# Will this change to a Trainium2 kernel pass its check?

The kernel runs 3 model parts in a row (gemma1b, dsv2, olmo1) on the 8 cores of one Trainium2 chip. It is written with Tile and Bass and kept as a source tree under src/, which a build step joins into one file. The check builds it, runs it in the instruction-level simulator with the race detector on, and compares the outputs with a reference. The source before the change passes.

## The change

~~~diff
--- a/src/common/stream.py
+++ b/src/common/stream.py
@@ -17,6 +17,11 @@
             for t in pause:
                 self.tc.nc.gpsimd.wait_ge(s.pool.sem, s.pool.n)
                 s.pool.up(self.tc.nc.gpsimd.memset(t[:], 0.0))
+            self._tick(self.tc.nc.gpsimd, "left")
+    def arrival(self, lanes, tensor, scratch):
+        with lanes.section("arrival", [tensor, scratch]) as s:
+            got = s.pool.up(self.tc.nc.gpsimd.tensor_copy(scratch[0:1, 0:1], tensor[0:1, 0, 0, 0:1]))
+            self.tc.nc.gpsimd.wait_ge(s.pool.sem, got)
             self._tick(self.tc.nc.gpsimd, "left")
     def gate(self, ahead=False):
         name = "pace" if ahead else self.last
--- a/src/dsv2/attn_out.py
+++ b/src/dsv2/attn_out.py
@@ -13,7 +13,7 @@
         pe, act, dve = s.pe, s.act, s.dve
         s.warm()
         for i, sums in enumerate(parts):
-            full = ffn.fold(nc, pe, c.ident, b[7][:, n * t * i : n * t * (i + 1)], lambda r: sums[:, r, :, :])
+            full = ffn.fold(nc, pe, c.ident, b[7][:, n * t * i : n * t * (i + 1)], lambda r: sums[:, r, :, :], env.stream.tick if second and i else None)
         y = b[7][:, : TILES * t].rearrange("p (n t) -> p n t", n=TILES)
         nc.vector.wait_ge(pe.sem, full)
         for first, last in ((0, G), (G, TILES)):
--- a/src/dsv2/ffn.py
+++ b/src/dsv2/ffn.py
@@ -1,5 +1,5 @@
 from src.common import ffn
-from src.common.consts import ACT
+from src.common.consts import ACT, ALU
 from src.dsv2.config import FIRST, HIDDEN_ROWS, OWN, SPLIT, TILES
 TILES_ROWS = list(enumerate(HIDDEN_ROWS))
 def prepare(env, *tensors):
@@ -8,12 +8,12 @@
 def prepare_lower(env, m):
     for t in (m.down0, m.down1):
         env.nc.gpsimd.memset(t[:, 5, :], 0.0)
-def _lift(nc, s, m, banks, tiles, hid, moving, columns, act):
+def _lift(nc, s, m, banks, tiles, hid, moving, columns):
     return ffn.lift(
         nc, s, banks, tiles, TILES,
         *(lambda i, k, w=w: w[k // 8][:, 684 * (k % 8) + 128 * i : 684 * (k % 8) + 128 * i + 128] for w in ((m.gate0, m.gate1), (m.up0, m.up1))),
         moving,
-        ACT.Silu, act, lambda i: hid[: HIDDEN_ROWS[i], i, :], columns,
+        ACT.Silu, lambda i: m.act[:, i, :], lambda i: hid[: HIDDEN_ROWS[i], i, :], columns,
     )
 def _lower(nc, s, m, banks, outs, hid, out, ready, columns):
     ffn.lower(
@@ -24,11 +24,33 @@
     )
 def lift(env, m):
     nc, b = env.nc, env.banks
-    with env.lanes.section("dsv2.lift", [m.ha, m.gate0, m.gate1, m.up0, m.up1, m.act, m.hida, m.hidb, *b[:6]]) as s:
+    n, last_rows = 8 * FIRST, HIDDEN_ROWS[-1]
+    with env.lanes.section("dsv2.lift", [m.ha, m.gate0, m.gate1, m.up0, m.up1, m.act, m.hida, m.hidb, *b[:7]]) as s:
+        pe, act, dve = s.pe, s.act, s.dve
         nc.vector.memset(m.hida[:, 5, :], 0.0)
-        clear = s.dve.up(nc.vector.memset(m.hidb[:, 5, :], 0.0))
-        nc.vector.wait_ge(s.dve.sem, clear)
-        _lift(nc, s, m, b[0:6], TILES_ROWS, m.hida, lambda k: m.ha[:, k, :], 8 * FIRST, lambda i: m.act[:, i // 2, 104 * (i % 2) :])
+        clear = dve.up(nc.vector.memset(m.hidb[:, 5, :], 0.0))
+        tiles = range(len(HIDDEN_ROWS))
+        def products(into, i, halves, w):
+            for k in range(8 * halves.start, 8 * halves.stop):
+                stationary = w[k // 8][:, 684 * (k % 8) + 128 * i : 684 * (k % 8) + 128 * i + 128]
+                last = nc.tensor.matmul(into, stationary, m.ha[:, k, :], start=k == 0, stop=k == TILES - 1)
+            return last
+        for i in tiles:
+            last = products(b[0][:, n * i : n * i + n], i, slice(0, 2), (m.gate0, m.gate1))
+        gates = pe.up(last)
+        for i in tiles:
+            products(b[1 + i][:, :n], i, slice(0, 1), (m.up0, m.up1))
+        ups = [pe.up(products(b[1 + i][:, :n], i, slice(1, 2), (m.up0, m.up1))) for i in tiles]
+        nc.scalar.wait_ge(pe.sem, gates)
+        lit = m.act[:].rearrange("p a b -> p (a b)")
+        nc.scalar.activation(lit[:, : 5 * n], b[0][:, : 5 * n], ACT.Silu)
+        done = act.up(nc.scalar.activation(lit[:last_rows, 5 * n : 6 * n], b[0][:last_rows, 5 * n : 6 * n], ACT.Silu))
+        nc.vector.wait_ge(act.sem, done)
+        nc.vector.wait_ge(dve.sem, clear)
+        for i in tiles:
+            rows = HIDDEN_ROWS[i]
+            nc.vector.wait_ge(pe.sem, ups[i])
+            dve.up(nc.vector.tensor_tensor(m.hida[:rows, i, :], lit[:rows, n * i : n * i + n], b[1 + i][:rows, :n], ALU.mult))
 def lower(env, m):
     nc, b = env.nc, env.banks
     with env.lanes.section("dsv2.lower", [m.hida, m.down0, m.down1, m.parta, *b[3:7]]) as s:
@@ -41,7 +63,7 @@
 def lift_piece(env, m, first, last):
     nc, b = env.nc, env.banks
     with env.lanes.section("dsv2.lift", [m.hb, m.gate0, m.gate1, m.up0, m.up1, m.act, m.hidb, *b[5 : 5 + min(3, last - first)]]) as s:
-        _lift(nc, s, m, b[5:8], TILES_ROWS[first:last], m.hidb, lambda k: m.hb[:, k, :], 8 * (OWN - FIRST), lambda i: m.act[:, i, :])
+        _lift(nc, s, m, b[5:8], TILES_ROWS[first:last], m.hidb, lambda k: m.hb[:, k, :], 8 * (OWN - FIRST))
 def lower_piece(env, m, first, last):
     nc, b = env.nc, env.banks
     half = first // SPLIT
--- a/src/dsv2/fold.py
+++ b/src/dsv2/fold.py
@@ -10,7 +10,7 @@
         nc.vector.wait_ge(s.pe.sem, full)
         s.dve.up(nc.vector.tensor_tensor(m.y1t[:, tiles, a:z], y, m.x1[:, tiles, a:z], ALU.add))
 def first(env, m):
-    _run(env, m, "dsv2.fold", m.sumsa, slice(0, TILES), 0, FIRST, env.banks[7])
+    _run(env, m, "dsv2.fold", m.sumsa, slice(0, TILES), 0, FIRST, env.banks[5])
 def second(env, m, half):
     tiles = slice(SPLIT * half, SPLIT * half + SPLIT)
     _run(env, m, "dsv2.fold", (m.sumsb0, m.sumsb1)[half], tiles, FIRST, OWN, env.banks[half])
--- a/src/gemma1b/fold.py
+++ b/src/gemma1b/fold.py
@@ -2,29 +2,36 @@
 from src.common.consts import ALU, gain
 from src.gemma1b.config import FIRST, OWN, SPLIT, TILES
 def run(env, m, second, out):
-    nc, lanes, c, b = env.nc, env.lanes, env.c, env.banks
+    start(env, m, second)
+    finish(env, m, second, out)
+def _view(m, second):
     a, z = (FIRST, OWN) if second else (0, FIRST)
-    t, x1 = z - a, m.x1b if second else m.x1
+    return z - a, m.fsq[:, :, : z - a], m.fold[:, :, : z - a]
+def start(env, m, second):
+    nc, c, bank = env.nc, env.c, env.banks[7]
+    t, sq, yg = _view(m, second)
     parts = [(0, TILES, m.sumsb)] if second else [(0, SPLIT, m.sumsa0), (SPLIT, TILES, m.sumsa1)]
-    uses = [*(sums for _, _, sums in parts), m.fold, m.fsq, m.rs, x1, out, c.ident, c.ones, c.gain, c.eps, b[7], b[6]]
-    with lanes.section("gemma.fold", uses) as s:
+    with env.lanes.section("gemma.fold", [*(sums for _, _, sums in parts), m.fold, m.fsq, c.ident, c.gain, bank]) as s:
         s.warm()
-        pe, act, dve = s.pe, s.act, s.dve
         for first, last, sums in parts:
-            full = ffn.fold(nc, pe, c.ident, b[7][:, first * t : last * t], lambda r: sums[:, r, :, :], None if second or first else env.stream.tick)
-        y = b[7][:, : TILES * t].rearrange("p (n t) -> p n t", n=TILES)
-        sq, yg = m.fsq[:, :, :t], m.fold[:, :, :t]
-        nc.scalar.wait_ge(pe.sem, full)
-        got = act.up(norms.squares(nc, sq, y))
-        nc.tensor.wait_ge(act.sem, got)
-        total = pe.up(norms.total(nc, c.ones, b[6][:, :t], lambda k: m.fsq[:, k, :t], TILES))
-        nc.vector.wait_ge(act.sem, got)
-        gained = dve.up(nc.vector.tensor_tensor(yg, y, norms.over_tokens(gain(c, "gemma1b_g_m2"), t), ALU.mult))
-        root = norms.root(nc, s, m.rs[:, :t], b[6][:, :t], c.eps[:, 0:1], (pe, total))
-        nc.vector.wait_ge(act.sem, root)
-        nc.vector.wait_ge(dve.sem, gained)
-        scaled = dve.up(nc.vector.tensor_tensor(yg, yg, norms.over_tiles(m.rs[:, :t], TILES), ALU.mult))
-        nc.vector.wait_ge(dve.sem, scaled)
-        dst = out[:, :, a:z] if out is c.y0t else out[:]
-        s.free(dve, dve.up(nc.vector.tensor_tensor(dst, yg, x1[:], ALU.add)), out)
+            full = ffn.fold(nc, s.pe, c.ident, bank[:, first * t : last * t], lambda r: sums[:, r, :, :])
+        y = bank[:, : TILES * t].rearrange("p (n t) -> p n t", n=TILES)
+        nc.scalar.wait_ge(s.pe.sem, full)
+        got = s.act.up(norms.squares(nc, sq, y))
+        s.free(s.act, got, m.fsq)
+        nc.vector.wait_ge(s.act.sem, got)
+        s.dve.up(nc.vector.tensor_tensor(yg, y, norms.over_tokens(gain(c, "gemma1b_g_m2"), t), ALU.mult))
+def finish(env, m, second, out):
+    nc, c, bank = env.nc, env.c, env.banks[6]
+    t, sq, yg = _view(m, second)
+    x1 = m.x1b if second else m.x1
+    with env.lanes.section("gemma.folded", [m.fold, m.fsq, m.rs2, x1, out, c.ones, c.eps, bank]) as s:
+        s.warm()
+        total = s.pe.up(norms.total(nc, c.ones, bank[:, :t], lambda k: sq[:, k, :], TILES))
+        root = norms.root(nc, s, m.rs2[:, :t], bank[:, :t], c.eps[:, 0:1], (s.pe, total))
+        nc.vector.wait_ge(s.act.sem, root)
+        scaled = s.dve.up(nc.vector.tensor_tensor(yg, yg, norms.over_tiles(m.rs2[:, :t], TILES), ALU.mult))
+        nc.vector.wait_ge(s.dve.sem, scaled)
+        dst = out[:, :, FIRST:] if out is c.y0t else out[:]
+        s.free(s.dve, s.dve.up(nc.vector.tensor_tensor(dst, yg, x1[:], ALU.add)), out)
 
--- a/src/gemma1b/plan.py
+++ b/src/gemma1b/plan.py
@@ -29,6 +29,7 @@
     "qsq": (A + 18240, [128, 2, 192], BF16),
     "rq": (A + 19008, [128, 2], F32),
     "rs2": (A + 19072, [128, 48], F32),
+    "arrived": (A + 19040, [128, 1], BF16),
     "pause": (W + 79744, [128, 1024], BF16),
     "qt": (A + 19776, [128, 2, 192], BF16),
     "sm": (A + 20544, [128, 2, 384], F32),
--- a/src/olmo1/entry.py
+++ b/src/olmo1/entry.py
@@ -1,26 +1,27 @@
 from src.common import norms
 from src.common.consts import ALU, gain
 from src.olmo1.config import OWN, TILES, WIDTH
-def run(env, m, x):
-    nc, lanes, c, b = env.nc, env.lanes, env.c, env.banks
-    uses = [x, m.mean, m.cen, m.cg, m.sq, m.rs, m.h, c.ones, c.gain, c.eps, b[6], b[7]]
-    with lanes.section("olmo.entry", uses) as s:
+def start(env, m, x):
+    nc, c, bank = env.nc, env.c, env.banks[6]
+    with env.lanes.section("olmo.centre", [x, m.mean, m.cen, m.cg, m.sq, c.ones, c.gain, bank]) as s:
+        pe, act, dve = s.pe, s.act, s.dve
         s.warm()
-        pe, act, dve = s.pe, s.act, s.dve
         mine = x[:, :, :OWN]
-        total = pe.up(norms.total(nc, c.ones, b[6][:, :OWN], lambda k: x[:, k, :OWN], TILES))
+        total = pe.up(norms.total(nc, c.ones, bank[:, :OWN], lambda k: x[:, k, :OWN], TILES))
         nc.vector.wait_ge(pe.sem, total)
-        mean = dve.up(nc.vector.tensor_scalar(m.mean[:], b[6][:, :OWN], -1.0 / WIDTH, None, ALU.mult))
+        mean = dve.up(nc.vector.tensor_scalar(m.mean[:], bank[:, :OWN], -1.0 / WIDTH, None, ALU.mult))
         nc.vector.wait_ge(dve.sem, mean)
         cen = dve.up(nc.vector.tensor_tensor(m.cen[:], mine, norms.over_tiles(m.mean[:], TILES), ALU.add))
         nc.scalar.wait_ge(dve.sem, cen)
-        sq = act.up(norms.squares(nc, m.sq[:], m.cen[:]))
+        s.free(act, act.up(norms.squares(nc, m.sq[:], m.cen[:])), m.sq)
         nc.vector.wait_ge(dve.sem, cen)
-        cg = dve.up(nc.vector.tensor_tensor(m.cg[:], m.cen[:], norms.over_tokens(gain(c, "olmo1_g_a"), OWN), ALU.mult))
-        nc.tensor.wait_ge(act.sem, sq)
-        total = pe.up(norms.total(nc, c.ones, b[7][:, :OWN], lambda k: m.sq[:, k, :], TILES))
-        root = norms.root(nc, s, m.rs[:, :OWN], b[7][:, :OWN], c.eps[:, 2:3], (pe, total))
-        nc.vector.wait_ge(act.sem, root)
-        nc.vector.wait_ge(dve.sem, cg)
-        dve.up(nc.vector.tensor_tensor(m.h[:], m.cg[:], norms.over_tiles(m.rs[:, :OWN], TILES), ALU.mult))
+        s.free(dve, dve.up(nc.vector.tensor_tensor(m.cg[:], m.cen[:], norms.over_tokens(gain(c, "olmo1_g_a"), OWN), ALU.mult)), m.cg)
+def finish(env, m):
+    nc, c, bank = env.nc, env.c, env.banks[7]
+    with env.lanes.section("olmo.entry", [m.cg, m.sq, m.rs, m.h, c.ones, c.eps, bank]) as s:
+        s.warm()
+        total = s.pe.up(norms.total(nc, c.ones, bank[:, :OWN], lambda k: m.sq[:, k, :], TILES))
+        root = norms.root(nc, s, m.rs[:, :OWN], bank[:, :OWN], c.eps[:, 2:3], (s.pe, total))
+        nc.vector.wait_ge(s.act.sem, root)
+        s.dve.up(nc.vector.tensor_tensor(m.h[:], m.cg[:], norms.over_tiles(m.rs[:, :OWN], TILES), ALU.mult))
 
--- a/src/olmo1/plan.py
+++ b/src/olmo1/plan.py
@@ -7,12 +7,12 @@
     "wv": (W + 138752, [128, 16, 256], BF16),
     "wo0": (W + 112384, [128, 8, 256], BF16),
     "wo1": (W + 146944, [128, 8, 256], BF16),
-    "mean": (A + 11520, [128, 6], F32),
-    "cen": (A + 11552, [128, 16, 6], F32),
-    "cg": (A + 11936, [128, 16, 6], F32),
-    "sq": (A + 12320, [128, 16, 6], BF16),
-    "rs": (A + 12512, [128, 8], F32),
-    "h": (A + 12544, [128, 16, 6], BF16),
+    "mean": (A + 3264, [128, 6], F32),
+    "cen": (A + 2496, [128, 16, 6], F32),
+    "cg": (A + 2880, [128, 16, 6], F32),
+    "sq": (A + 20320, [128, 16, 6], BF16),
+    "rs": (A + 20704, [128, 8], F32),
+    "h": (A + 20512, [128, 16, 6], BF16),
     "hall": (A + 13280, [128, 8, 16, 6], BF16),
     "qk": (A + 14816, [128, 192], BF16),
     "turned": (A + 15200, [128, 192], F32),
--- a/src/schedule.py
+++ b/src/schedule.py
@@ -90,7 +90,7 @@
     stream.gate()
     down0, down1 = g_layer.lower_loads(env, g)
     more = d_layer.attention_loads(env, d)
-    stream.run((down0, [more["w_kv"]], down1, more["w_o"]))
+    stream.run((down0, [more["w_kv"]], down1, [more["w_q"]]))
     d_ffn.prepare(env, d.gate0, d.gate1, d.up0)
     d_keys.prepare(env, d)
     g_ffn.first(env, g, d_layer.folding(env, d, d.wkv, lambda i: [i]))
@@ -103,9 +103,10 @@
         stream.sent(env.lanes)
         stream.gate()
         more = d_layer.attention_loads(env, d)
-        stream.batch(more["w_q"])
+        stream.run(([more["w_lift"]], more["w_o"]))
         d_layer.pack_kv(env, d)
-        g_ffn.lift_piece(env, g, 0, 3)
+        g_ffn.lift_piece(env, g, 0, 3, other=d_layer.folding(env, d, d.wq, lambda i: ((0, 1, 2, 3), (4, 5, 6), (7, 8))[i]))
+        d_layer.pack_q(env, d)
         nc.scalar.preload_act_table_set(LOG_EXP)
         g_fold.run(env, g, False, d.y0a)
         r.gather(2, d.y0a[:, :FOLDED, :])
@@ -114,10 +115,9 @@
         r.gather(4, d.lat[:])
         stream.sent(env.lanes, [g.pause])
         stream.gate()
-        stream.run([load] for load in (more["w_lift"], *lifts[:3]))
+        stream.run([load] for load in lifts[:3])
         nc.scalar.preload_act_table_set(GELU)
-        g_ffn.lift_piece(env, g, 3, 7, banks=(3, 4, 0), other=d_layer.folding(env, d, d.wq, lambda i: ((0, 1, 2), (3, 4), (5, 6), (7, 8))[i]))
-        d_layer.pack_q(env, d)
+        g_ffn.lift_piece(env, g, 3, 7, banks=(3, 4, 0))
         d_ffn.prepare(env, d.up1)
         d_ffn.prepare_lower(env, d)
         nc.scalar.preload_act_table_set(LOG_EXP)
@@ -138,16 +138,15 @@
         r.scatter(1, d.part0[:])
         d_mix.products(env, d, 1)
         r.scatter(2, d.part1[:])
-        stream.sent(env.lanes)
-        stream.gate()
-        stream.batch(d_layer.lift_loads(env, d)[3])
         d_attn_out.run(env, d, False)
         r.gather(3, d.h2a[:])
         g_ffn.lower_piece(env, g, 0, 9)
         d_attn_out.run(env, d, True)
+        stream.gate()
+        stream.batch(d_layer.lift_loads(env, d)[3])
         r.gather(4, d.h2b[:])
         r.scatter(5, g.partb[:])
-        stream.sent(env.lanes, [g.pause])
+        stream.arrival(env.lanes, d.hall2b, g.arrived)
         env.nc.scalar.preload_act_table_set(SILU)
 def dsv2_ffn(env, d, o):
     stream = env.stream
@@ -159,6 +158,7 @@
     d_ffn.lift(env, d)
     d_ffn.pack_more(env, d)
     d_ffn.lift_piece(env, d, 0, 2)
+    d_ffn.lift_piece(env, d, 2, 4)
     d_ffn.lower(env, d)
 def tail(env, g, d, o, outs):
     nc, tc = env.nc, env.tc
@@ -166,23 +166,22 @@
     into = [d.sumsa[:], o.hall[:], o.mixall[:], d.sumsb0[:], d.sumsb1[:], o.res[:], y0[:], d.rows0[:], d.rows1[:], o.rows[:]]
     with Round(tc, into) as r:
         r.scatter(0, d.parta[:])
-        d_ffn.lift_piece(env, d, 2, 4)
+        d_ffn.lift_piece(env, d, 4, 6)
         nc.scalar.preload_act_table_set(LOG_EXP)
-        g_fold.run(env, g, True, env.c.y0t)
+        g_fold.start(env, g, True)
         d_fold.first(env, d)
-        o_entry.run(env, o, d.y1t)
+        o_cache.run(env, o, 0)
+        o_entry.start(env, o, d.y1t)
+        o_cache.run(env, o, 1, banks=(3, 4, 5))
+        o_entry.finish(env, o)
         r.gather(1, o.h[:])
         r.scatter(5, d.y1t[:, :, 0:6].rearrange("p (s n) t -> p s n t", s=8))
-        nc.scalar.preload_act_table_set(SILU)
+        o_cache.run(env, o, 2)
+        g_fold.finish(env, g, True, env.c.y0t)
+        o_cache.run(env, o, 3, banks=(3, 4, 5))
         g_output.rows(env, g)
         g_output.own(env, g, y0)
         r.to_rank0(6, g.nat[:48, :], g_output.place(y0))
-        for tile in range(4, 6):
-            o_cache.run(env, o, tile - 4)
-            d_ffn.lift_piece(env, d, tile, tile + 1)
-        nc.scalar.preload_act_table_set(LOG_EXP)
-        o_cache.run(env, o, 2, banks=(6, 7, 3))
-        o_cache.run(env, o, 3, banks=(4, 3, 0))
         d_ffn.lower_piece(env, d, 0, 8)
         r.scatter(3, d.partb0[:])
         o_token.run(env, o)
~~~

## Review

What do the stages of src/schedule.py from dsv2_out to the tail work on before the change?

~~~text
$ cat -n src/schedule.py | sed -n '132,211p'
132	def dsv2_out(env, d, g, o):
133	    stream = env.stream
134	    with Round(env.tc, [d.sumsx[:], d.sums0[:], d.sums1[:], d.hall2a[:], d.hall2b[:], g.sumsb[:]]) as r:
135	        d_mix.start(env, d)
136	        r.scatter(0, d.partx[:])
137	        d_mix.products(env, d, 0)
138	        r.scatter(1, d.part0[:])
139	        d_mix.products(env, d, 1)
140	        r.scatter(2, d.part1[:])
141	        stream.sent(env.lanes)
142	        stream.gate()
143	        stream.batch(d_layer.lift_loads(env, d)[3])
144	        d_attn_out.run(env, d, False)
145	        r.gather(3, d.h2a[:])
146	        g_ffn.lower_piece(env, g, 0, 9)
147	        d_attn_out.run(env, d, True)
148	        r.gather(4, d.h2b[:])
149	        r.scatter(5, g.partb[:])
150	        stream.sent(env.lanes, [g.pause])
151	        env.nc.scalar.preload_act_table_set(SILU)
152	def dsv2_ffn(env, d, o):
153	    stream = env.stream
154	    stream.gate()
155	    stream.run(d_layer.lower_loads(env, d))
156	    more = o_layer.loads(env, o)
157	    for loads in (more["k"][:2], more["k"][2:], more["qkv"][:1], more["qkv"][1:], more["v"], more["wo"]):
158	        stream.batch(*loads)
159	    d_ffn.lift(env, d)
160	    d_ffn.pack_more(env, d)
161	    d_ffn.lift_piece(env, d, 0, 2)
162	    d_ffn.lower(env, d)
163	def tail(env, g, d, o, outs):
164	    nc, tc = env.nc, env.tc
165	    y0 = g_output.buffer(env)
166	    into = [d.sumsa[:], o.hall[:], o.mixall[:], d.sumsb0[:], d.sumsb1[:], o.res[:], y0[:], d.rows0[:], d.rows1[:], o.rows[:]]
167	    with Round(tc, into) as r:
168	        r.scatter(0, d.parta[:])
169	        d_ffn.lift_piece(env, d, 2, 4)
170	        nc.scalar.preload_act_table_set(LOG_EXP)
171	        g_fold.run(env, g, True, env.c.y0t)
172	        d_fold.first(env, d)
173	        o_entry.run(env, o, d.y1t)
174	        r.gather(1, o.h[:])
175	        r.scatter(5, d.y1t[:, :, 0:6].rearrange("p (s n) t -> p s n t", s=8))
176	        nc.scalar.preload_act_table_set(SILU)
177	        g_output.rows(env, g)
178	        g_output.own(env, g, y0)
179	        r.to_rank0(6, g.nat[:48, :], g_output.place(y0))
180	        for tile in range(4, 6):
181	            o_cache.run(env, o, tile - 4)
182	            d_ffn.lift_piece(env, d, tile, tile + 1)
183	        nc.scalar.preload_act_table_set(LOG_EXP)
184	        o_cache.run(env, o, 2, banks=(6, 7, 3))
185	        o_cache.run(env, o, 3, banks=(4, 3, 0))
186	        d_ffn.lower_piece(env, d, 0, 8)
187	        r.scatter(3, d.partb0[:])
188	        o_token.run(env, o)
189	        o_scores.products(env, o)
190	        o_scores.weights(env, o)
191	        d_ffn.lower_piece(env, d, 8, 16)
192	        r.scatter(4, d.partb1[:])
193	        o_scores.flip(env, o)
194	        o_mix.run(env, o)
195	        r.gather(2, o.mix[:])
196	        on_rank0(tc, lambda: g_output.store(env, y0, outs[0], after=r.last_send()))
197	        d_fold.second(env, d, 0)
198	        d_output.rows(env, d, 0)
199	        r.to_rank0(7, d.nat0[:32, :], d_output.place(d.rows0))
200	        on_rank0(tc, lambda: d_output.store(env, d, 0, outs[1]))
201	        d_fold.second(env, d, 1)
202	        d_output.rows(env, d, 1)
203	        r.to_rank0(8, d.nat1[:32, :], d_output.place(d.rows1))
204	        o_output.project(env, o)
205	        r.to_rank0(9, o.y[:48, :], o_output.place(o.rows))
206	        on_rank0(tc, lambda: (d_output.store(env, d, 1, outs[1]), o_output.store(env, o, outs[2])))
~~~

The lines of src/schedule.py showed stream.sent and stream.gate in pairs. What do sent, gate, tick, run and batch in src/common/stream.py wait for and raise?

~~~text
$ cat -n src/common/stream.py | sed -n '1,70p'
1	class Stream:
2	    DEPTH = 8
3	    def __init__(self, tc):
4	        self.tc, self.turn = tc, 0
5	        self.sems = [tc.alloc_semaphore(f"stream{i}") for i in range(self.DEPTH)]
6	        self.lines = {name: tc.alloc_semaphore(name) for name in ("pace", "left")}
7	        self.counts, self.last, self.need = dict.fromkeys(self.lines, 0), "pace", None
8	    def tick(self):
9	        self._tick(self.tc.nc.tensor, "pace")
10	    def _tick(self, engine, name):
11	        engine.nop().then_inc(self.lines[name], 1)
12	        self.counts[name] += 1
13	        self.last = name
14	    def sent(self, lanes, pause=()):
15	        with lanes.section("sent", list(pause[:1])) as s:
16	            s.pool.up(self.tc.nc.gpsimd.nop())
17	            for t in pause:
18	                self.tc.nc.gpsimd.wait_ge(s.pool.sem, s.pool.n)
19	                s.pool.up(self.tc.nc.gpsimd.memset(t[:], 0.0))
20	            self._tick(self.tc.nc.gpsimd, "left")
21	    def gate(self, ahead=False):
22	        name = "pace" if ahead else self.last
23	        self.need = self.lines[name], self.counts[name] + ahead
24	    def batch(self, *loads, queue=None):
25	        queue = queue or self.tc.nc.sync
26	        sem = self.sems[self.turn % self.DEPTH]
27	        loads = list(loads)
28	        tensors = list({id(load[0]): load[0] for load in loads}.values())
29	        with self.tc.tile_critical(name=f"load{self.turn}", done={(sem, 16 * len(loads)): [t[:] for t in tensors]}):
30	            if self.need:
31	                queue.wait_ge(*self.need)
32	                self.need = None
33	            for tensor, source, *dst in loads:
34	                queue.dma_start(dst[0] if dst else tensor[:], source).then_inc(sem, 16)
35	        self.turn += 1
36	    def run(self, batches):
37	        for loads in batches:
38	            self.batch(*loads)
39	def pieces(tensor, source, cuts, dst=None):
40	    dst = tensor[:] if dst is None else dst
41	    edges = [0, *cuts, source.shape[1]]
42	    return [(tensor, source[:, a:z, :], dst[:, a:z, :]) for a, z in zip(edges, edges[1:])]
~~~

The lines of src/schedule.py showed the olmo and gemma stages taking tiles from o and g, and the olmo entry also taking d.y1t. Where does src/olmo1/plan.py place the tiles?

~~~text
$ cat -n src/olmo1/plan.py | sed -n '1,70p'
1	from src.common.arena import BF16, F32, WEIGHT as W, WORK as A
2	TABLE = {
3	    **{f"k{i}": (W + 71424 + 6144 * i, [128, 24, 128], BF16) for i in range(4)},
4	    "v": (W + 46848, [128, 96, 128], BF16),
5	    "wq": (W + 96000, [128, 16, 256], BF16),
6	    "wk": (W + 104192, [128, 16, 256], BF16),
7	    "wv": (W + 138752, [128, 16, 256], BF16),
8	    "wo0": (W + 112384, [128, 8, 256], BF16),
9	    "wo1": (W + 146944, [128, 8, 256], BF16),
10	    "mean": (A + 11520, [128, 6], F32),
11	    "cen": (A + 11552, [128, 16, 6], F32),
12	    "cg": (A + 11936, [128, 16, 6], F32),
13	    "sq": (A + 12320, [128, 16, 6], BF16),
14	    "rs": (A + 12512, [128, 8], F32),
15	    "h": (A + 12544, [128, 16, 6], BF16),
16	    "hall": (A + 13280, [128, 8, 16, 6], BF16),
17	    "qk": (A + 14816, [128, 192], BF16),
18	    "turned": (A + 15200, [128, 192], F32),
19	    "qr": (A + 15968, [128, 192], BF16),
20	    "vt": (A + 16352, [128, 96], F32),
21	    "prod": (A + 16736, [128, 96], F32),
22	    "s": (A + 17120, [128, 96], F32),
23	    "st": (A + 17504, [128, 16], F32),
24	    "p": (A + 17568, [128, 128], BF16),
25	    "inv": (A + 17824, [128, 96], F32),
26	    "pt": (A + 18336, [128, 96], BF16),
27	    "new": (A + 18528, [128, 128], F32),
28	    "t": (A + 19040, [128, 96], F32),
29	    "mix": (A + 19424, [128, 2, 48], BF16),
30	    "mixall": (A + 52256, [128, 8, 2, 48], BF16),
31	    "res": (A + 30400, [128, 8, 2, 6], BF16),
32	    "yt": (A + 30592, [128, 96], BF16),
33	    "rows": (A + 7424, [128, 2048], BF16),
34	    "y": (A + 31296, [128, 256], BF16),
35	}
~~~

The lines of src/schedule.py did not show any placement of memory. Where does src/gemma1b/plan.py place rs2, rq, qt, fsq, fold and the neighbours of the new tile arrived?

~~~text
$ cat -n src/gemma1b/plan.py | sed -n '1,80p'
1	from src.common.arena import BF16, CONST, F32, WEIGHT as W, WORK as A
2	TABLE = {
3	    "wk": (W, [128, 9, 256], BF16),
4	    "wv": (W + 4608, [128, 9, 256], BF16),
5	    "wq": (W + 9216, [128, 9, 256], BF16),
6	    "wo": (W + 13824, [128, 2, 1152], BF16),
7	    "gate": (W + 22080, [128, 9, 864], BF16),
8	    "up0": (W + 37632, [128, 7, 864], BF16),
9	    "up1": (W + 49728, [128, 2, 864], BF16),
10	    "down0": (W + 53184, [128, 7, 640], BF16),
11	    "down1": (W + 62144, [128, 7, 512], BF16),
12	    "xo": (A, [128, 1152], BF16),
13	    "xt": (A + 2304, [128, 9, 48], F32),
14	    "sq": (A + 4032, [128, 9, 48], BF16),
15	    "xg": (A + 4896, [128, 9, 48], F32),
16	    "rs": (A + 49600, [128, 48], F32),
17	    "kprod": (A + 6624, [128, 4, 48], F32),
18	    "ksq": (A + 7392, [128, 2, 48], BF16),
19	    "krs": (A + 7584, [128, 48], F32),
20	    "kvo": (A + 7776, [128, 4, 48], BF16),
21	    "kvall": (A + 8160, [128, 8, 4, 48], BF16),
22	    "xgo": (A + 11232, [128, 9, 48], BF16),
23	    "xq": (W + 69312, [128, 2, 1152], BF16),
24	    "sqq": (W + 73920, [128, 9, 192], BF16),
25	    "xgq": (A + 20544, [128, 9, 192], BF16),
26	    "vt": (A + 47008, [128, 2, 384], BF16),
27	    "v": (A + 43168, [128, 3, 256], BF16),
28	    "qprod": (A + 15168, [128, 4, 192], F32),
29	    "qsq": (A + 18240, [128, 2, 192], BF16),
30	    "rq": (A + 19008, [128, 2], F32),
31	    "rs2": (A + 19072, [128, 48], F32),
32	    "pause": (W + 79744, [128, 1024], BF16),
33	    "qt": (A + 19776, [128, 2, 192], BF16),
34	    "sm": (A + 20544, [128, 2, 384], F32),
35	    "p": (A + 23616, [128, 2, 384], BF16),
36	    "inv": (A + 25152, [128, 192], F32),
37	    "qraw": (A + 25920, [128, 2, 192], F32),
38	    "kraw": (A + 27456, [128, 2, 48], F32),
39	    "pt": (A + 28224, [128, 3, 192], BF16),
40	    "st": (A + 29376, [128, 16], F32),
41	    "mix": (A + 29440, [128, 2, 192], BF16),
42	    "yhead0": (A + 15168, [128, 8, 5, 24], BF16),
43	    "yhead1": (A + 17088, [128, 8, 4, 24], BF16),
44	    "ysums0": (A + 49792, [128, 8, 5, 24], BF16),
45	    "ysums1": (A + 51712, [128, 8, 4, 24], BF16),
46	    "t": (A + 30208, [128, 9, 48], F32),
47	    "h20": (A + 31936, [128, 5, 32], BF16),
48	    "h21": (A + 32256, [128, 4, 32], BF16),
49	    "h2c": (A + 32512, [128, 9, 16], BF16),
50	    "x1": (A + 45280, [128, 9, 32], F32),
51	    "x1b": (CONST + 1920, [128, 9, 16], F32),
52	    "hall0": (A + 32800, [128, 8, 5, 32], BF16),
53	    "hall1": (A + 35360, [128, 8, 4, 32], BF16),
54	    "hallc": (A + 37408, [128, 8, 9, 16], BF16),
55	    "act": (A, [128, 3, 256], F32),
56	    "hida": (A + 3072, [128, 7, 256], BF16),
57	    "hidb": (A + 52096, [128, 7, 128], BF16),
58	    "parta0": (A + 6912, [128, 8, 5, 32], BF16),
59	    "parta1": (A + 9472, [128, 8, 4, 32], BF16),
60	    "partb": (A, [128, 8, 9, 16], BF16),
61	    "sumsa0": (A + 20544, [128, 8, 5, 32], BF16),
62	    "sumsa1": (A + 23104, [128, 8, 4, 32], BF16),
63	    "sumsb": (A + 49792, [128, 8, 9, 16], BF16),
64	    "fold": (A + 11520, [128, 9, 32], F32),
65	    "fsq": (A + 12672, [128, 9, 32], BF16),
66	    "nat": (A + 20736, [128, 1152], BF16),
67	}
~~~

The diff and the plans gave the offsets: the new olmo tiles at A+2496 to A+3288 and A+20320 to A+20736, arrived at A+19040, rs2 at A+19072. Which dsv2 tiles of src/dsv2/plan.py lie in those bytes?

~~~text
$ cat -n src/dsv2/plan.py | sed -n '1,80p'
1	from src.common.arena import BF16, CONST, F32, WEIGHT as W, WORK as A
2	TABLE = {
3	    "wkv": (W + 69312, [128, 16, 576], BF16),
4	    "wq": (W + 87744, [128, 16, 384], BF16),
5	    "wqr": (W + 100032, [128, 9, 128], BF16),
6	    "lift": (W + 104128, [128, 4, 512], BF16),
7	    "wo": (W + 108224, [128, 2, 2048], BF16),
8	    "gate0": (W + 116480, [128, 5568], BF16),
9	    "gate1": (W + 127616, [128, 5568], BF16),
10	    "up0": (W, [128, 5568], BF16),
11	    "up1": (W + 11136, [128, 5568], BF16),
12	    "down0": (W + 22272, [128, 6, 1024], BF16),
13	    "down1": (W + 34560, [128, 6, 1024], BF16),
14	    "wkr": (A + 25152, [128, 9, 128], BF16),
15	    "wtmp": (A + 39712, [128, 2, 576], F32),
16	    "y0a": (CONST + 5536, [128, 9, 32], BF16),
17	    "yall0": (W + 138752, [128, 8, 5, 32], BF16),
18	    "yall1": (W + 141312, [128, 8, 4, 32], BF16),
19	    "sqall": (W + 143360, [128, 9, 256], BF16),
20	    "rsq": (A + 53952, [128, 2], F32),
21	    "xga": (A + 13280, [128, 16, 6], F32),
22	    "xgb": (A + 13664, [128, 16, 26], F32),
23	    "sq": (A + 15328, [128, 9, 32], BF16),
24	    "sqa": (A + 15328, [128, 16, 6], BF16),
25	    "sqb": (A + 15520, [128, 16, 26], BF16),
26	    "lv": (A + 13280, [128, 4, 256], BF16),
27	    "rs": (A + 17376, [128, 32], F32),
28	    "lat": (A + 17504, [128, 5, 32], BF16),
29	    "latg": (A + 17824, [128, 4, 32], F32),
30	    "lsq": (A + 18336, [128, 4, 32], BF16),
31	    "lrs": (A + 18592, [128, 32], F32),
32	    "mixa": (A + 18720, [128, 2, 48], BF16),
33	    "mixb": (A + 18912, [128, 2, 208], BF16),
34	    "latall": (A + 29920, [128, 8, 5, 32], BF16),
35	    "q": (A + 32480, [128, 3, 256], BF16),
36	    "kn": (A + 34016, [128, 2, 256], BF16),
37	    "kr": (A + 16352, [128, 2, 256], BF16),
38	    "v": (A + 36064, [128, 2, 256], BF16),
39	    "t": (A + 47008, [128, 2, 256], F32),
40	    "kt": (A + 20736, [128, 2, 256], F32),
41	    "sm": (W + 146944, [128, 4, 256], F32),
42	    "st": (A + 53888, [128, 16], F32),
43	    "p": (W + 138752, [128, 4, 256], BF16),
44	    "inv": (W + 140800, [128, 2, 256], F32),
45	    "pt": (W + 144896, [128, 2, 2, 256], BF16),
46	    "partx": (A + 37088, [128, 8, 16, 6], BF16),
47	    "part0": (A + 38624, [128, 8, 8, 26], BF16),
48	    "part1": (A + 41952, [128, 8, 8, 26], BF16),
49	    "sumsx": (A + 22848, [128, 8, 16, 6], BF16),
50	    "sums0": (A + 24384, [128, 8, 8, 26], BF16),
51	    "sums1": (A + 27712, [128, 8, 8, 26], BF16),
52	    "x1": (A + 32480, [128, 16, 32], F32),
53	    "h2a": (A + 16352, [128, 16, 6], BF16),
54	    "h2b": (A + 16544, [128, 16, 26], BF16),
55	    "hall2a": (A + 3328, [128, 8, 16, 6], BF16),
56	    "hall2b": (A + 4864, [128, 8, 16, 26], BF16),
57	    "ha": (A + 17504, [128, 16, 48], BF16),
58	    "hb": (A + 37088, [128, 16, 208], BF16),
59	    "act": (A + 34560, [128, 3, 208], F32),
60	    "hida": (A + 19744, [128, 6, 48], BF16),
61	    "hidb": (A, [128, 6, 208], BF16),
62	    "parta": (A + 23232, [128, 8, 16, 6], BF16),
63	    "sumsa": (A + 24768, [128, 8, 16, 6], BF16),
64	    "partb0": (A + 37920, [128, 8, 8, 26], BF16),
65	    "partb1": (A + 41248, [128, 8, 8, 26], BF16),
66	    "sumsb0": (A + 44576, [128, 8, 8, 26], BF16),
67	    "sumsb1": (A + 47904, [128, 8, 8, 26], BF16),
68	    "y1t": (A + 51232, [128, 16, 32], BF16),
69	    "rows0": (A + 3328, [128, 2, 1024], BF16),
70	    "rows1": (A + 26304, [128, 2, 1024], BF16),
71	    "nat0": (A + 23232, [128, 1024], BF16),
72	    "nat1": (A + 20736, [128, 1024], BF16),
73	}
~~~

The dsv2 plan gave hall2b at A+4864, hidb at A+0 to A+2496, ha at A+17504, hida at A+19744 to A+20320 and nat1 at A+20736. The change also moves the folding of wq, pack_q, some of the loads from attention_loads and the batch of lift_loads. What do they read and write in src/dsv2/layer.py?

~~~text
$ cat -n src/dsv2/layer.py | sed -n '1,80p'
1	from src.common.consts import ACT, ALU, gain
2	from src.common.stream import pieces
3	from src.dsv2.config import GEMMA_TILES as G, TILES
4	def rows(env, name):
5	    return env.ins["dsv2_" + name].rearrange("(k p) n -> p k n", p=128)
6	def attention_loads(env, m):
7	    loads = {name: (w, rows(env, name)) for w, name in ((m.wkv, "w_kv"), (m.wq, "w_q"), (m.lift, "w_lift"))}
8	    loads["w_o"] = pieces(m.wo, rows(env, "w_o"), (1,))
9	    return loads
10	def fold(nc, s, m, c, w, k, freed):
11	    g = lambda k: gain(c, "dsv2_g_a")[:, k : k + 1]
12	    if k + G < TILES:
13	        term = m.wtmp[:, k % 2, : w.shape[2]]
14	        if k - 2 in freed:
15	            nc.scalar.wait_ge(s.dve.sem, freed[k - 2])
16	        nc.vector.wait_ge(s.act.sem, s.act.up(nc.scalar.activation(term, w[:, k + G, :], ACT.Copy, scale=g(k + G))))
17	        freed[k] = s.dve.up(nc.vector.scalar_tensor_tensor(w[:, k, :], w[:, k, :], g(k), term, ALU.mult, ALU.add))
18	    else:
19	        freed[k] = s.dve.up(nc.vector.tensor_scalar(w[:, k, :], w[:, k, :], g(k), None, ALU.mult))
20	def folding(env, m, w, tiles):
21	    freed = {}
22	    return (w, m.wtmp, env.c.gain), lambda s, i: [fold(env.nc, s, m, env.c, w, k, freed) for k in tiles(i)]
23	def pack_kv(env, m):
24	    with env.lanes.section("dsv2.pack", [m.wkv, m.wkr]) as s:
25	        kv = m.wkv[:, :G, 512:576].unsqueeze(2).to_broadcast([128, G, 2, 64])
26	        s.pool.up(env.nc.gpsimd.tensor_copy(m.wkr[:].rearrange("p k (r e) -> p k r e", r=2), kv))
27	def pack_q(env, m):
28	    with env.lanes.section("dsv2.pack", [m.wq, m.wqr]) as s:
29	        q = m.wq[:, :G, :].rearrange("p k (h e) -> p k h e", h=2)[:, :, :, 128:192]
30	        s.pool.up(env.nc.gpsimd.tensor_copy(m.wqr[:].rearrange("p k (h e) -> p k h e", h=2), q))
31	def lift_loads(env, m):
32	    out = []
33	    for name, tensors in (("w_gate", (m.gate0, m.gate1)), ("w_up", (m.up0, m.up1))):
34	        for i, t in enumerate(tensors):
35	            out.append((t, rows(env, name)[:, 8 * i : 8 * i + 8, :], t[:, : 8 * 684].rearrange("p (k n) -> p k n", k=8)))
36	    return out
37	def lower_loads(env, m):
38	    out = []
39	    for i, t in enumerate((m.down0, m.down1)):
40	        down = env.ins["dsv2_w_down"][:, 1024 * i : 1024 * i + 1024]
41	        out.append([(t, down[:640, :].rearrange("(k p) n -> p k n", p=128), t[:, :5, :]), (t, down[640:, :], t[:44, 5, :])])
42	    return out
~~~

The lines of src/dsv2/layer.py showed that folding rewrites its weight in place and pack_q then copies part of it. How does src/dsv2/attn_out.py run its two halves, and what runs on which engine after the fold that now ticks?

~~~text
$ cat -n src/dsv2/attn_out.py | sed -n '1,60p'
1	from src.common import ffn, norms
2	from src.common.consts import ALU, gain
3	from src.dsv2.config import FIRST, GEMMA_TILES as G, OWN, SPLIT, TILES
4	from src.dsv2.ffn import pack as ffn_pack
5	def run(env, m, second):
6	    nc, lanes, c, b = env.nc, env.lanes, env.c, env.banks
7	    a, z = (FIRST, OWN) if second else (0, FIRST)
8	    t = z - a
9	    parts, n = ((m.sums0, m.sums1), SPLIT) if second else ((m.sumsx,), TILES)
10	    xg, sq, out = (m.xgb, m.sqb, m.h2b) if second else (m.xga, m.sqa, m.h2a)
11	    uses = [*parts, m.x1, sq, xg, m.rs, out, m.y0a, c.ident, c.ones, c.gain, c.eps, b[6], b[7]] + [m.hall2a, m.ha] * second
12	    with lanes.section("dsv2.attn_out", uses) as s:
13	        pe, act, dve = s.pe, s.act, s.dve
14	        s.warm()
15	        for i, sums in enumerate(parts):
16	            full = ffn.fold(nc, pe, c.ident, b[7][:, n * t * i : n * t * (i + 1)], lambda r: sums[:, r, :, :])
17	        y = b[7][:, : TILES * t].rearrange("p (n t) -> p n t", n=TILES)
18	        nc.vector.wait_ge(pe.sem, full)
19	        for first, last in ((0, G), (G, TILES)):
20	            x1 = dve.up(nc.vector.tensor_tensor(m.x1[:, first:last, a:z], m.y0a[:, : last - first, a:z], y[:, first:last, :], ALU.add))
21	        nc.scalar.wait_ge(dve.sem, x1)
22	        squared = act.up(norms.squares(nc, sq[:], m.x1[:, :, a:z]))
23	        nc.vector.wait_ge(dve.sem, x1)
24	        scaled = dve.up(nc.vector.tensor_tensor(xg[:], m.x1[:, :, a:z], norms.over_tokens(gain(c, "dsv2_g_m"), t), ALU.mult))
25	        nc.tensor.wait_ge(act.sem, squared)
26	        total = pe.up(norms.total(nc, c.ones, b[6][:, :t], lambda k: sq[:, k, :], TILES))
27	        root = norms.root(nc, s, m.rs[:, a:z], b[6][:, :t], c.eps[:, 2:3], (pe, total))
28	        if second:
29	            s.free(dve, ffn_pack(nc, s, m), m.ha)
30	        nc.vector.wait_ge(act.sem, root)
31	        nc.vector.wait_ge(dve.sem, scaled)
32	        s.free(dve, dve.up(nc.vector.tensor_tensor(out[:], xg[:], norms.over_tiles(m.rs[:, a:z], TILES), ALU.mult)), out)
~~~

The stream file showed that tick raises pace on the tensor engine, and that a batch opens a tile_critical, waits in it for self.need if that is set, and then starts its DMAs. Which lines of src tick, gate ahead, define Round or place y0t?

~~~text
$ grep -rnE 'tick\b|tick\(|ahead|class Round|import Round|\by0t|Round\b.*=|queue=|dma_start\(|add_manual_dep|issue_after|manual_schedule|no_sync_barrier' src
src/olmo1/output.py:24:    env.nc.sync.dma_start(rows[:, :, 0:256], m.y[:SEQS, :])
src/olmo1/output.py:25:    env.nc.sync.dma_start(rows[:, :, 256:], m.rows[:SEQS, 256:])
src/gemma1b/output.py:7:    with env.lanes.section("gemma.rows", [c.y0t, c.ident, m.nat, b[4], b[5]]) as s:
src/gemma1b/output.py:8:        leave.rows(env.nc, s, b[4:6], c.ident, lambda k: c.y0t[:, k, :], OWN, TILES, m.nat)
src/gemma1b/output.py:14:    env.nc.sync.dma_start(place(every)(0), m.nat[:OWN, :])
src/gemma1b/output.py:18:        piece = env.nc.sync.dma_start(out[at : at + 96, :], every[at : at + 96, :])
src/gemma1b/output.py:19:        env.tc.add_manual_dep(piece.ins, after.ins.name, late, reason="the last send goes first")
src/gemma1b/fold.py:14:            full = ffn.fold(nc, pe, c.ident, b[7][:, first * t : last * t], lambda r: sums[:, r, :, :], None if second or first else env.stream.tick)
src/gemma1b/fold.py:28:        dst = out[:, :, a:z] if out is c.y0t else out[:]
src/schedule.py:34:from src.common.exchange import Round, on_rank0
src/schedule.py:43:    with tc.manual_schedule():
src/schedule.py:56:        stream.batch(*loads, queue=nc.scalar)
src/schedule.py:130:    env.nc.gpsimd.tensor_copy(env.c.y0t[:, :, :OWN], d.y0a[:])
src/schedule.py:171:        g_fold.run(env, g, True, env.c.y0t)
src/common/stream.py:8:    def tick(self):
src/common/stream.py:9:        self._tick(self.tc.nc.tensor, "pace")
src/common/stream.py:10:    def _tick(self, engine, name):
src/common/stream.py:20:            self._tick(self.tc.nc.gpsimd, "left")
src/common/stream.py:21:    def gate(self, ahead=False):
src/common/stream.py:22:        name = "pace" if ahead else self.last
src/common/stream.py:23:        self.need = self.lines[name], self.counts[name] + ahead
src/common/stream.py:24:    def batch(self, *loads, queue=None):
src/common/stream.py:34:                queue.dma_start(dst[0] if dst else tensor[:], source).then_inc(sem, 16)
src/common/setup.py:49:    nc.sync.dma_start(t.turns[:], t.tables[:, :])
src/common/setup.py:50:    nc.sync.dma_start(c.pos[:, 0:2], t.where[:, 0:2])
src/common/setup.py:54:            nc.sync.dma_start(t.grow2[at : at + rows, :], ins[name].rearrange("(r d) -> r d", d=128))
src/common/setup.py:57:        nc.sync.dma_start(t.grow2[row : row + 1, :].rearrange("p (r d) -> p r d", r=2), twice)
src/common/setup.py:59:        nc.sync.dma_start(t.cs2[:, i, :, :], ins["dsv2_" + name].rearrange("(q p) d -> p q d", p=128))
src/common/consts.py:31:    "y0t": (CONST + 6528, [128, 9, 48], BF16),
src/common/ffn.py:2:def lift(nc, s, banks, tiles, depth, gate, up, moving, act_fn, act, hidden, columns, split=0, tick=None, between=None):
src/common/ffn.py:16:                elif i == 0 and tick:
src/common/ffn.py:17:                    tick()
src/common/ffn.py:70:def fold(nc, pe, ident, into, parts, tick=None):
src/common/ffn.py:73:        if tick and r == 0:
src/common/ffn.py:74:            tick()
src/common/exchange.py:4:class Round:
src/dsv2/output.py:13:    env.nc.sync.dma_start(dst[0, 0], nat[:OWN, :])
src/dsv2/output.py:14:    env.nc.sync.dma_start(dst[0, 1:4], every[OWN:, 0, :])
src/dsv2/output.py:15:    env.nc.sync.dma_start(dst[1], every[:, 1, :])
~~~

Line 31 of src/common/consts.py places y0t with 48 columns, so the slice from 32 on keeps 16. The grep put the head of fold at line 70 of src/common/ffn.py. Where in its body does fold call tick, before or after the last matmul whose count it returns?

~~~text
$ cat -n src/common/ffn.py | sed -n '68,90p'
68	def in_halves(split, first, second):
69	    return lambda n: first[:, :, n, :] if n < split else second[:, :, n - split, :]
70	def fold(nc, pe, ident, into, parts, tick=None):
71	    for r in range(8):
72	        last = nc.tensor.matmul(into, ident[:, :], parts(r), start=r == 0, stop=r == 7)
73	        if tick and r == 0:
74	            tick()
75	    return pe.up(last)
~~~

Line 43 of src/schedule.py uses manual_schedule and fold ticks after its first matmul, lines 71 to 74 of src/common/ffn.py. How does Round in src/common/exchange.py issue its transfers?

~~~text
$ cat -n src/common/exchange.py | sed -n '1,80p'
1	from concourse import mybir
2	from concourse.libnrt import get_dma_mask_from_physical, logical_to_physical_core_id, PhysicalAddress
3	CHIP = [list(range(8))]
4	class Round:
5	    def __init__(self, tc, into):
6	        self.tc, self.into = tc, into
7	    def __enter__(self):
8	        self.ctx = self.tc.collective(replica_groups=CHIP, shared_outs=self.into, sems=len(self.into))
9	        self.cc = self.ctx.__enter__()
10	        return self
11	    def __exit__(self, *exc):
12	        return self.ctx.__exit__(*exc)
13	    def _send(self, i, mine, **how):
14	        count = self.cc.remote_dma_broadcast_einops(self.into[i], mine, remote_sem=self.cc.sems[i], **how)
15	        self.cc.wait_inc(self.cc.sems[i], count, acquire=[self.into[i]])
16	    def gather(self, i, mine, pattern="R p n t -> S p R n t"):
17	        self._send(i, mine, repeat=pattern)
18	    def scatter(self, i, mine, pattern="R p S n t -> S p R n t"):
19	        self._send(i, mine, rearrange=pattern)
20	    def last_send(self):
21	        return self.cc.last_trigger
22	    def to_rank0(self, i, mine, place):
23	        tc, cc, every = self.tc, self.cc, self.into[i]
24	        for arm in tc.SwitchCoreId(engines=[mybir.EngineType.Pool], n=128):
25	            rank = arm.logical % 8
26	            if rank:
27	                pid, rid, mask = _route(arm, 0)
28	                cc.remote_dma(place(rank), mine, remote_sem=cc.sems[i], pid=pid, routing_id=rid, dma_engine_mask=mask)
29	            else:
30	                phys = [logical_to_physical_core_id(arm.logical + r, arm.node_id_4) for r in range(8)]
31	                total = sum(get_dma_mask_from_physical(p, phys[0]).bit_count() for p in phys[1:])
32	                cc.wait_inc(cc.sems[i], total, acquire=[every])
33	def _route(arm, rank):
34	    phys = logical_to_physical_core_id(arm.logical - arm.logical % 8 + rank, arm.node_id_4)
35	    to = PhysicalAddress.from_phys(phys, node_id=arm.node_id_4)
36	    return to.pnc, to.rid, get_dma_mask_from_physical(int(arm) % 128, phys)
37	def on_rank0(tc, body):
38	    for arm in tc.SwitchCoreId(engines=[mybir.EngineType.SP], n=128):
39	        if arm.logical % 8 == 0:
40	            body()
~~~

Lines 8 to 32 of src/common/exchange.py open a collective; gather and scatter follow their send with wait_inc on the semaphore of that index, while in to_rank0 the other ranks send and rank 0 alone calls wait_inc. They did not show which engine executes the waits of the collective or when peers may write into shared_outs. Where does lib/concourse describe wait_inc of a Tile collective?

~~~text
$ grep -rnE 'shared_outs|def wait_inc|def collective|wait_inc\(' lib/concourse/tile.py
(library or docs, not printed)
~~~

The grep pointed to lib/concourse/tile.py lines 727 to 797 for wait_inc. Does that wait hold the Pool queue, or the readers?

~~~text
$ cat -n lib/concourse/tile.py | sed -n '727,806p'
(library or docs, not printed)
~~~

The docstring of wait_inc in lib/concourse/tile.py answers that on one of a collective's own semaphores (not a kept one) and without block_collective the call executes nothing itself; this core's later accesses to the acquire= buffers wait for the arrivals, as do some other instructions listed there. Hazards weighed: moved olmo tiles, rs2, arrived, sumsb under sumsb1, gate counts, split sections, earlier w_q.

## Verdict

1. The change splits gemma fold and olmo entry, batches the dsv2 lift, moves tiles and loads, and replaces two sent gates.
2. Bytes: olmo cen, cg and mean fill A+2496 to A+3288, between hidb (ends 6*208*2=2496) and rows0 (A+3328). sq, h and rs fill A+20320 to A+20736, between dsv2 hida (19744+576) and nat. gemma fold and fsq end at 12672+576=13248, below hall at 13280. arrived (19040) meets ha's end and dead mixb; rs2 begins at 19072.
3. Splits: waits inside one section become section edges; fsq, sq and cg are freed at their last writer's count.
4. Lift: gates end before Silu; each product waits for its ups count, the Silu count and clear. Banks 0 to 6 are listed.
5. Gates: manual_schedule, opened here without engines=, has each engine issue its instructions in traced order. The pace tick follows the first sums1 matmul on the tensor queue, before the gated up1 load. The arrival copy on gpsimd follows gather 4 and scatter 5, whose wait_inc, on the round's own semaphores and without block_collective, executes nothing itself.
6. w_q is loaded after w_kv and folded in three pieces (indices 0 to 2) before pack_q; wtmp starts where hallc ends, A+39712.
7. Weightiest: sumsb (A+49792 to A+52096) shares its bytes up to A+51232 with peer-written sumsb1. Its read still precedes olmo entry on the tensor queue, hence gather 1, which peers' o_token likely needs before scatter 4. It comes out safe. The body of o_token was not read, so that link stays slightly open.

Forecast: passes.

## The check

~~~text
tile_stack_gemma1b_dsv2_olmo1.py: 48 modules, 1856 lines
Relative error of output 0 in the simulator: 4.981e-03
Relative error of output 1 in the simulator: 6.575e-03
Relative error of output 2 in the simulator: 7.441e-03
1 passed
~~~

## What the pass rests on

The check passed with output errors of 4.981e-03, 6.575e-03 and 7.441e-03, so the change holds for this run, without showing which choice carries it. Does moving cen alone back to A+11552, under the fold that now lives from start to finish, break the kernel?

The split of gemma fold keeps m.fold, at A+11520 to A+12672, live from start to finish, with olmo entry start traced between. The new offset of cen, A+2496, keeps it outside those bytes. At the old offset A+11552 the 384 bytes of cen cover bytes 32 to 416 of fold, among them columns written by gemma fold start. The write of cen is traced between start and finish, and finish does not rewrite those bytes before it reads them, so finish should multiply centred olmo values, and the simulator should stop at its read of m.fold as bytes now of another tensor.

~~~diff
--- a/src/olmo1/plan.py
+++ b/src/olmo1/plan.py
@@ -8,7 +8,7 @@
     "wo0": (W + 112384, [128, 8, 256], BF16),
     "wo1": (W + 146944, [128, 8, 256], BF16),
     "mean": (A + 3264, [128, 6], F32),
-    "cen": (A + 2496, [128, 16, 6], F32),
+    "cen": (A + 11552, [128, 16, 6], F32),
     "cg": (A + 2880, [128, 16, 6], F32),
     "sq": (A + 20320, [128, 16, 6], BF16),
     "rs": (A + 20704, [128, 8], F32),
~~~

bad read: the build likely succeeds, then the simulator reports the vector multiply of m.fold by rs2 in finish of src/gemma1b/fold.py as reading bytes that conflict with olmo cen.

~~~text
tile_stack_gemma1b_dsv2_olmo1.py: 48 modules, 1856 lines
E   concourse.bass_interp.WorkerFailure: Worker process crashed during simulation: 1 (exit code 1), 2 (exit code 1), 3 (exit code 1), 4 (exit code 1), 5 (exit code 1), 6 (exit code 1), 7 (exit code 1), 8 (exit code 1)
E   Worker 1 raised RuntimeError: Attempt to read data for sbuf tensor timed_kernel/gemma_fold_173 (id: 86) accessed memory that's potentially conflicting with
E     - timed_kernel/olmo_cen_257 (debug: Some(OpDebugInfo(OpDebugInfoData { op_name: None, tensorizer_id: None, filename: Some("tile_stack_gemma1b_dsv2_olmo1.py"), lineno: Some(22), bass_funcname: Some("common_arena__Arena.lay"), kernel_name: Some("test_tile_stack_gemma1b_dsv2_olmo1:timed_kernel"), 
E    [len(self.mem_ids) = 206]
E   caused by RuntimeError: in instruction I-3050: OpDebugInfo(OpDebugInfoData { op_name: None, tensorizer_id: None, filename: Some("tile_stack_gemma1b_dsv2_olmo1.py"), lineno: Some(997), bass_funcname: Some("gemma1b_fold__finish"), kernel_name: Some("test_tile_stack_gemma1b_dsv2_olmo1:timed_kernel"), 
E   (The other workers' errors are in this exception's `raised`, and on stderr.)
1 failed
~~~

## Why

In the changed src/gemma1b/fold.py, start writes m.fold and finish reads it; in the tail of src/schedule.py, olmo entry start, which writes cen, is traced between them. The fold tile occupies A+11520 to A+12672; the change to src/olmo1/plan.py puts cen at A+2496, outside those bytes, and the check passed. With cen alone put back at A+11552, workers 1 to 8 crashed, and worker 1 reported gemma1b_fold__finish reading gemma_fold in memory potentially conflicting with olmo_cen. The runs do not isolate the other moved tiles, the gates, the batched dsv2 lift or the earlier w_q load. In these versions, cen on fold's bytes held where fold's last read was traced before cen's write, and failed where that write was traced between fold's write and its read; with the split, separate bytes held.

Read before the verdict: src/schedule.py:132-211, src/common/stream.py:1-70, src/olmo1/plan.py:1-70, src/gemma1b/plan.py:1-80, src/dsv2/plan.py:1-80, src/dsv2/layer.py:1-80, src/dsv2/attn_out.py:1-60, src/common/ffn.py:68-90, src/common/exchange.py:1-80, lib/concourse/tile.py:727-806.
